# Will this change to a Trainium2 kernel pass its check?

The kernel runs 3 model parts in a row (gemma270, modernb, openelm) on the 8 cores of one Trainium2 chip. It is written with Tile and Bass and kept as a source tree under src/, which a build step joins into one file. The check builds it, runs it in the instruction-level simulator with the race detector on, and compares the outputs with a reference. The source before the change passes.

## The change

~~~diff
--- a/src/openelm/plan.py
+++ b/src/openelm/plan.py
@@ -55,8 +55,8 @@
         self.vals = past(k, "v_past")
         def rows(n, width):
             return plan("e_w" + n, [P, CH, width], groups(ins["openelm_w_" + n][:, :], EACH), view=grouped(EACH))
+        self.o = plan("e_wo", [P, QT, D], blocks(ins["openelm_w_o"][:, :]))
         self.q, self.k, self.v = rows("q", 768), rows("k", 192), rows("v", 192)
-        self.o = plan("e_wo", [P, QT, D], blocks(ins["openelm_w_o"][:, :]))
         self.gate, self.up = rows("gate", HIDDEN), rows("up", HIDDEN)
         down = ins["openelm_w_down"]
         self.down = plan("e_wdown", [P, HT - 1, D], blocks(down[: P * (HT - 1), :]))
--- a/src/schedule.py
+++ b/src/schedule.py
@@ -180,6 +180,7 @@
     store_y0(k)
     m_mlp.gate(k, w)
     k.stream.free(w.gate, w.up)
+    k.stream.send(2)
     m_mlp.down(k, w)
     k.stream.free(w.down)
 def store_y0(k):
@@ -201,7 +202,8 @@
     e_qkv.values(k, w)
     e_attn.score(k)
     e_attn.soft(k)
-    nc.sync.dma_start(k.outs[1][:, :], k.m.y1[:, :, :].rearrange("r p f -> (r p) f"))
+    for r in range(8):
+        nc.sync.dma_start(k.outs[1][64 * r : 64 * r + 64, :], k.m.y1[r, :, :])
     e_attn.mix(k, w)
     e_out.project(k, w)
     k.x.gather("every", (pl.every[:], pl.send[:], "R p f -> S p R f", {}))
~~~

## Review

The diff moves the e_wo plan ahead of e_wq, adds k.stream.send(2) after the m_mlp gate weights are freed, and splits the y1 store into eight transfers. Where are the stream's send and free defined, and which places in src call them or touch y1?

~~~text
$ grep -rnE 'stream\.|def send|def free|def plan|y1' src
src/modernb/plan.py:41:        self.y1 = k.nc.dram_tensor("y1_all", [8, OWN, D], BF16)
src/modernb/plan.py:44:        def plan(name, rows, cols, split=packed):
src/modernb/plan.py:45:            return k.stream.plan("m_w" + name, [P, rows // P, cols], split(k.ins["modernb_w_" + name][:, :]))
src/modernb/plan.py:49:        self.down = k.stream.plan("m_wdown", [P, HT, D], groups(k.ins["modernb_w_down"][:, :], EACH), view=grouped(EACH))
src/schedule.py:37:    return [t[:] for t in (*kept, m.own, m.halo, e.last, e.every, e.parts)] + [g.y0[:, :, :], m.y1[:, :, :]]
src/schedule.py:44:    k.stream.send(3)
src/schedule.py:84:    k.stream.free(w.k, w.v, w.q)
src/schedule.py:85:    k.stream.send(behind=[pl.keys[l][B], pl.vals[l][B]])
src/schedule.py:90:    k.stream.free(w.o)
src/schedule.py:91:    k.stream.send()
src/schedule.py:104:    k.stream.free(w.gate, w.up)
src/schedule.py:105:    k.stream.send(1 if l == 0 else 2)
src/schedule.py:113:    k.stream.free(w.down)
src/schedule.py:122:def send_kv(k, l, t, w):
src/schedule.py:157:    k.stream.send(behind=[k.m.own, k.m.halo])
src/schedule.py:169:    k.stream.free(w.k, w.q, w.v)
src/schedule.py:170:    k.stream.send()
src/schedule.py:178:    k.stream.free(w.o)
src/schedule.py:179:    k.stream.send()
src/schedule.py:182:    k.stream.free(w.gate, w.up)
src/schedule.py:184:    k.stream.free(w.down)
src/schedule.py:196:    k.x.gather("y1", (k.m.y1[:, :, :], k.m.rows[:], "R p f -> S R p f", {}))
src/schedule.py:197:    k.stream.send(behind=[pl.last])
src/schedule.py:204:    nc.sync.dma_start(k.outs[1][:, :], k.m.y1[:, :, :].rearrange("r p f -> (r p) f"))
src/gemma/plan.py:63:        def plan(name, rows, cols, each=None):
src/gemma/plan.py:66:            return k.stream.plan(f"g{layer}_{name}", shape, groups(src, each), view=grouped(each)) if each else k.stream.plan(f"g{layer}_{name}", shape, packed(src))
src/common/stream.py:14:    def plan(self, name, shape, src, rows=None, view=None):
src/common/stream.py:32:    def send(self, most=None, behind=()):
src/common/stream.py:50:    def free(self, *tensors):
src/common/exchange.py:2:SLOTS = ("g0a", "g0b", "g1a", "g1b", "hand", "y0a", "y0b", "last", "y1", "every", "parts")
src/openelm/plan.py:51:    return k.stream.plan("e_" + name, [P, PAIRS, KT * 64], src, rows=ROWS)
src/openelm/plan.py:54:        ins, plan = k.ins, k.stream.plan
~~~

The grep places plan, send and free in src/common/stream.py lines 14, 32 and 50, and the y1 gather and store at src/schedule.py lines 196 and 204. How does the stream place a planned weight in SBUF, on which queue does send issue it, and what does send require to be freed first?

~~~text
$ cat -n src/common/stream.py | sed -n '1,75p'
1	from src.common.arena import BF16
2	RING, PIECE, WINDOW = 8, 5 * 1024, 3
3	class Load:
4	    def __init__(self, tensor, dst, src, span):
5	        self.tensor, self.dst, self.src, self.span = tensor, dst, src, span
6	    def pieces(self):
7	        count = self.dst.shape[1]
8	        step = max(1, PIECE * count // (self.span.stop - self.span.start))
9	        return [slice(i, min(i + step, count)) for i in range(0, count, step)]
10	class Stream:
11	    def __init__(self, k):
12	        self.k, self.shelf, self.loads, self.sent, self.piece, self.live = k, k.arena.shelf["ring"], [], 0, 0, {}
13	        self.sems = [k.tc.alloc_semaphore(f"stream{i}") for i in range(RING)]
14	    def plan(self, name, shape, src, rows=None, view=None):
15	        size = 2
16	        for n in shape[1:]:
17	            size *= n
18	        if self.shelf.at + size > self.shelf.end:
19	            self.shelf.reopen()
20	        first = self.shelf.at
21	        tensor = self.shelf.put(name, shape, BF16)
22	        self.loads.append(Load(tensor, view(tensor[:]) if view else tensor[:rows], src, range(first, self.shelf.at)))
23	        return tensor
24	    def ready(self, most):
25	        out = []
26	        for load in self.loads[self.sent : self.sent + (most or len(self.loads))]:
27	            if any(load.span.start < other.stop and other.start < load.span.stop for other in self.live.values()):
28	                break
29	            self.live[load.tensor.name] = load.span
30	            out.append(load)
31	        return out
32	    def send(self, most=None, behind=()):
33	        nc, loads, table, under_way = self.k.nc, self.ready(most), {}, []
34	        if not loads:
35	            return
36	        with self.k.tc.tile_critical(name=f"stream{self.sent}", done=table):
37	            if behind:
38	                nc.sync.keepalive_nop([nc.sync.lower_ap(t[:]) for t in behind])
39	            for load in loads:
40	                for piece in load.pieces():
41	                    if len(under_way) >= WINDOW:
42	                        nc.sync.wait_ge(*under_way[-WINDOW])
43	                    sem = self.sems[self.piece % RING]
44	                    under_way.append((sem, 16 * sum(sem is other for other, _ in under_way) + 16))
45	                    nc.sync.dma_start(load.dst[:, piece], load.src[:, piece]).then_inc(sem, 16)
46	                    table[under_way[-1]] = [load.tensor[:]]
47	                    self.piece += 1
48	                self.sent += 1
49	            table[under_way[-1]].extend(t[:] for t in behind)
50	    def free(self, *tensors):
51	        for tensor in tensors:
52	            del self.live[tensor.name]
53	def packed(matrix, rows=128):
54	    return matrix.rearrange("(p c) n -> p c n", p=rows)
55	def blocks(matrix, rows=128):
56	    return matrix.rearrange("(c p) n -> p c n", p=rows)
57	def groups(matrix, each, rows=128):
58	    return matrix.rearrange("(c p e) n -> p c e n", p=rows, e=each)
59	def grouped(each):
60	    return lambda t: t.rearrange("p (c e) n -> p c e n", e=each)
~~~

The first grep listed the stream calls in src/schedule.py from line 44 to line 197, with the y1 store at line 204. In what order do lines 150 to 225 send, free and use the weights, and which e_ calls follow the new send and the moved plan?

~~~text
$ cat -n src/schedule.py | sed -n '150,225p'
150	    enter.hand(k, 4)
151	    enter.receive(k)
152	    for tokens, bank in ((a, 5), (b, 6)):
153	        rows.turn(k, tokens, bank)
154	        k.x.gather("y0" + tokens.g.name, (k.g.y0[:, tokens.g.first : tokens.g.first + tokens.n, :], tokens.rows[:], "R p f -> S R p f", {}))
155	    constants(k)
156	    beat(k, 3, 10)
157	    k.stream.send(behind=[k.m.own, k.m.halo])
158	    m_attn.clear(k)
159	    for n in (HALO, OWN):
160	        m_norm.stats(k, n)
161	    for n in (HALO, OWN):
162	        m_norm.center(k, n)
163	    m_norm.residual(k)
164	    m_qkv.keys(k, w)
165	    m_qkv.queries(k, w)
166	    m_qkv.values(k, w, 0)
167	    m_attn.score(k)
168	    m_qkv.values(k, w, 1)
169	    k.stream.free(w.k, w.q, w.v)
170	    k.stream.send()
171	    for i in range(3):
172	        m_attn.soft(k, i)
173	    beat(k, 0, 16)
174	    for i in range(3):
175	        m_attn.turn(k, i)
176	    m_attn.mix(k)
177	    m_out.project(k, w)
178	    k.stream.free(w.o)
179	    k.stream.send()
180	    store_y0(k)
181	    m_mlp.gate(k, w)
182	    k.stream.free(w.gate, w.up)
183	    m_mlp.down(k, w)
184	    k.stream.free(w.down)
185	def store_y0(k):
186	    for g in GROUPS:
187	        first, end = g.first // 2, (g.first + g.n) // 2
188	        for r in range(8):
189	            dst = k.outs[0][:, :].rearrange("(i r q) d -> r i q d", r=8, q=2)[r, first:end]
190	            k.nc.sync.dma_start(dst, k.g.y0[r, g.first : g.first + g.n, :].rearrange("(i q) d -> i q d", q=2))
191	def openelm(k):
192	    nc, pl, w = k.nc, k.e, k.ew
193	    k.x.scatter("last", (pl.last[:], k.m.rows[40:, :], "R (S b) f -> S (b R) f", {"b": 3}))
194	    for i in range(9):
195	        cache.transpose(k, k.kpast, i)
196	    k.x.gather("y1", (k.m.y1[:, :, :], k.m.rows[:], "R p f -> S R p f", {}))
197	    k.stream.send(behind=[pl.last])
198	    e_qkv.enter(k)
199	    e_qkv.project(k, w)
200	    e_qkv.turn(k)
201	    e_qkv.values(k, w)
202	    e_attn.score(k)
203	    e_attn.soft(k)
204	    nc.sync.dma_start(k.outs[1][:, :], k.m.y1[:, :, :].rearrange("r p f -> (r p) f"))
205	    e_attn.mix(k, w)
206	    e_out.project(k, w)
207	    k.x.gather("every", (pl.every[:], pl.send[:], "R p f -> S p R f", {}))
208	    e_mlp.gate(k, w)
209	    e_mlp.down(k, w)
210	    k.x.gather("parts", (pl.parts[:], pl.part[:], "R p f -> S p R f", {}))
211	    e_mlp.total(k)
212	    nc.sync.dma_start(k.outs[2][:, :], pl.rows[:])
~~~

Stream.plan places weights in sequence in the shelf named ring and reopens it at its end; ready stops at the first load overlapping a live span; the last send in schedule.py is line 197. What sizes and order do the e_ weights have in src/openelm/plan.py, and are other ring loads planned between them?

~~~text
$ cat -n src/openelm/plan.py | sed -n '1,75p'
1	from src.common.arena import F32, P
2	from src.common.gains import Gains
3	from src.common.stream import blocks, grouped, groups
4	from src.openelm.config import ALL, CH, COLS, D, EACH, HIDDEN, HT, KT, KV, NT, OWN, PAIRS, QT, ROWS, SENT
5	class Plan:
6	    def __init__(self, k):
7	        wire, work, side, const = (k.arena.shelf[n].put for n in ("wire", "work", "side", "const"))
8	        self.raw = side("e_raw", [ALL, 512], F32)
9	        self.pick = const("e_pick", [ALL, OWN])
10	        self.tail = const("e_tail", [1, P + KT * COLS])
11	        self.angles = side("e_angles", [2, 4, 32])
12	        self.turn = const("e_turn", [P, 2], F32)
13	        self.norm = Gains(k, "e_norm", ["openelm_g_a"], D, EACH, 0.0, D**0.5, "cache")
14	        self.norm2 = Gains(k, "e_norm2", ["openelm_g_m"], D, EACH, 0.0, D**0.5, "cache")
15	        self.qnorm = Gains(k, "e_qnorm", ["openelm_g_qn"], P, 1, 0.0, 8.0 * 0.125, "cache")
16	        self.knorm = Gains(k, "e_knorm", ["openelm_g_kn"], P, 1, 0.0, 8.0, "cache")
17	        k.arena.shelf["cache"].reopen()
18	        self.keys = k.arena.shelf["cache"].put("e_keys", [P, PAIRS, KT // 2, P])
19	        self.q2 = side("e_q2", [P, OWN, KV, 2, 4])
20	        self.last = wire("e_last", [ALL, 768])
21	        k.arena.shelf["work"].reopen()
22	        self.x = work("e_x", [P, CH, OWN], F32)
23	        self.sq = work("e_sq", [P, CH, OWN])
24	        self.rs = work("e_rs", [P, OWN], F32)
25	        self.xr = work("e_xr", [P, CH, OWN], F32)
26	        self.h = work("e_h", [P, CH, OWN])
27	        self.qk, self.qksq, self.q = (work("e_" + n, [P, NT, OWN]) for n in ("qk", "qksq", "q"))
28	        self.rqk, self.qt, self.qu = (work("e_" + n, [P, NT, OWN], F32) for n in ("rqk", "qt", "qu"))
29	        self.vt = work("e_vt", [P, 2, OWN])
30	        self.v = work("e_v", [OWN, KV, 2, 64])
31	        self.top = work("e_top", [ROWS + 1, COLS])
32	        self.m = work("e_m", [COLS, 1], F32)
33	        self.diag = work("e_diag", [COLS, COLS])
34	        self.low = work("e_low", [ROWS + 1, COLS], F32)
35	        self.soft = work("e_soft", [ROWS + 1, PAIRS, KT, 4], F32)
36	        self.p = work("e_p", [ROWS + 1, PAIRS, KT, 4])
37	        self.inv = work("e_inv", [P, COLS], F32)
38	        self.head = work("e_head", [P, OWN, KV, 4])
39	        self.mix = work("e_mix", [P, QT, OWN])
40	        self.x1 = work("e_x1", [P, CH, OWN], F32)
41	        self.send = work("e_send", [P, SENT], F32)
42	        self.every = wire("e_every", [P, 8, SENT], F32)
43	        self.gate = work("e_gate", [P, HT, ALL])
44	        self.hid = side("e_hid", [P, HT, ALL])
45	        self.part = work("e_part", [P, CH * ALL])
46	        self.parts = wire("e_parts", [P, 8, CH * ALL])
47	        self.y = work("e_y", [P, CH, ALL])
48	        self.rows = work("e_rows", [ALL, D])
49	def past(k, name):
50	    src = k.ins["openelm_" + name][:, :, :, :].rearrange("b k (p t) d -> p (b k) (t d)", p=ROWS)
51	    return k.stream.plan("e_" + name, [P, PAIRS, KT * 64], src, rows=ROWS)
52	class Weights:
53	    def __init__(self, k):
54	        ins, plan = k.ins, k.stream.plan
55	        self.vals = past(k, "v_past")
56	        def rows(n, width):
57	            return plan("e_w" + n, [P, CH, width], groups(ins["openelm_w_" + n][:, :], EACH), view=grouped(EACH))
58	        self.q, self.k, self.v = rows("q", 768), rows("k", 192), rows("v", 192)
59	        self.o = plan("e_wo", [P, QT, D], blocks(ins["openelm_w_o"][:, :]))
60	        self.gate, self.up = rows("gate", HIDDEN), rows("up", HIDDEN)
61	        down = ins["openelm_w_down"]
62	        self.down = plan("e_wdown", [P, HT - 1, D], blocks(down[: P * (HT - 1), :]))
63	        self.down2 = plan("e_wdown2", [P, 1, D], blocks(down[HIDDEN - P :, :]))
~~~

A send that finds loads ready issues them in a tile_critical section on the sync queue, and free only edits the live table. What are the shapes and the planning order of the modernb weights in src/modernb/plan.py lines 36 to 55, which precede or follow the e_ weights in the ring?

~~~text
$ cat -n src/modernb/plan.py | sed -n '1,55p'
1	from src.common.arena import BF16, F32, P
2	from src.common.gains import Gains
3	from src.common.stream import blocks, grouped, groups, packed
4	from src.modernb.config import ALL, CH, D, EACH, HALO, HT, OWN, PAIRS, RUNS
5	class Plan:
6	    def __init__(self, k):
7	        k.arena.shelf["work"].reopen()
8	        work, side, const, wire = (k.arena.shelf[n].put for n in ("work", "side", "const", "wire"))
9	        self.odd = side("m_odd", [P, 5, 80])
10	        self.hand = side("m_hand", [80, D])
11	        self.own, self.halo = wire("m_own", [OWN, D]), wire("m_halo", [HALO, D])
12	        self.raw = {OWN: self.own, HALO: self.halo}
13	        self.turns = {OWN: side("m_turns_own", [OWN, 2, P]), HALO: side("m_turns_halo", [HALO, 2, P])}
14	        self.cos, self.sin = side("m_cos", [P, ALL]), side("m_sin", [P, ALL])
15	        self.q = side("m_q", [P, PAIRS, P])
16	        self.band = const("m_band", [P, ALL])
17	        self.places = side("m_places", [P, 2 * ALL + 1], F32)
18	        self.norm = Gains(k, "m_norm", ["modernb_g_a"], D, CH, 0.0, 1.0, "cache")
19	        self.norm2 = Gains(k, "m_norm2", ["modernb_g_m"], D, CH, 0.0, D**0.5, "cache")
20	        self.stat = {OWN: work("m_stat_own", [OWN, 16], F32), HALO: work("m_stat_halo", [HALO, 16], F32)}
21	        self.flat = {OWN: work("m_flat_own", [OWN, D]), HALO: work("m_flat_halo", [HALO, D])}
22	        self.x = work("m_x", [P, CH, OWN], F32)
23	        self.h = work("m_h", [P, CH, ALL])
24	        self.kb, self.kt, self.ku = (work("m_" + n, [P, PAIRS, ALL]) for n in ("kb", "kt", "ku"))
25	        self.k = work("m_k", [P, PAIRS, ALL])
26	        self.qb, self.qt, self.qu = (work("m_" + n, [P, PAIRS, OWN]) for n in ("qb", "qt", "qu"))
27	        self.v = [work(f"m_v{i}", [P, D]) for i in range(2)]
28	        self.p = [work(f"m_p{i}", [P, 2, ALL]) for i in range(RUNS)]
29	        self.pt = [work(f"m_pt{i}", [P, PAIRS, P]) for i in range(2)]
30	        self.diag = [work(f"m_diag{i}", [P, 2, P]) for i in range(RUNS)]
31	        self.soft = [work(f"m_soft{i}", [P, 4, 2], F32) for i in range(RUNS)]
32	        self.mix = work("m_mix", [P, PAIRS, OWN])
33	        self.xb = work("m_xb", [P, CH, OWN])
34	        self.c, self.sq = work("m_c", [P, CH, OWN], F32), work("m_sq", [P, CH, OWN])
35	        self.cg, self.rs = work("m_cg", [P, CH, OWN], F32), work("m_rs", [P, OWN], F32)
36	        self.h2 = work("m_h2", [P, CH, OWN])
37	        self.gel = [work(f"m_gel{i}", [P, 3, OWN]) for i in range(2)]
38	        self.hid = work("m_hid", [P, HT, OWN])
39	        self.y = work("m_y", [P, CH, OWN])
40	        self.rows = work("m_rows", [OWN, D])
41	        self.y1 = k.nc.dram_tensor("y1_all", [8, OWN, D], BF16)
42	class Weights:
43	    def __init__(self, k):
44	        def plan(name, rows, cols, split=packed):
45	            return k.stream.plan("m_w" + name, [P, rows // P, cols], split(k.ins["modernb_w_" + name][:, :]))
46	        self.k, self.q, self.v = (plan(n, D, D) for n in "kqv")
47	        self.o = plan("o", D, D, blocks)
48	        self.gate, self.up = plan("gate", D, 1152), plan("up", D, 1152)
49	        self.down = k.stream.plan("m_wdown", [P, HT, D], groups(k.ins["modernb_w_down"][:, :], EACH), view=grouped(EACH))
~~~

Stream takes its room from k.arena.shelf["ring"], whose bounds the lines so far did not show. Where are the ring shelf's start and end, its put and reopen, and the constants P, D, QT, CH, HT, HIDDEN, EACH, PAIRS, KT and OWN set?

~~~text
$ grep -rnE 'ring|def put|def reopen|^[A-Z, ]*\b(P|D|QT|CH|HT|HIDDEN|EACH|PAIRS|KT|OWN)\b[A-Z, ]* = ' src
src/modernb/config.py:1:D, CH = 768, 6
src/modernb/config.py:2:PAIRS, RUNS = 6, 3
src/modernb/config.py:3:HT, EACH = 9, 3
src/modernb/config.py:5:OWN, HALO = 64, 128
src/gemma/config.py:1:D, CH = 640, 5
src/gemma/config.py:3:HT = 16
src/gemma/config.py:14:EACH = 4
src/common/arena.py:4:P = 128
src/common/arena.py:11:    "ring": (108 * 1024, 99 * 1024 + 512),
src/common/arena.py:19:    def reopen(self):
src/common/arena.py:21:    def put(self, name, shape, dtype=BF16):
src/common/stream.py:12:        self.k, self.shelf, self.loads, self.sent, self.piece, self.live = k, k.arena.shelf["ring"], [], 0, 0, {}
src/openelm/config.py:1:D, CH, EACH = 1536, 12, 4
src/openelm/config.py:2:OWN, ALL = 3, 24
src/openelm/config.py:3:QT, KV = 6, 3
src/openelm/config.py:5:ROWS, KT = 120, 8
src/openelm/config.py:6:PAIRS = OWN * KV
src/openelm/config.py:8:HIDDEN, HT = 448, 4
src/build.py:6:module's names by string (globals(), getattr on a module), assignments to another module's names.
~~~

The plan lines show e_wq and e_wo equal at 18432 bytes a partition, with e_wk and e_wv at 4608 each; src/common/arena.py line 11 gives the ring. What do put and reopen do with the offsets, and does reopen release or order tensors that held those bytes?

~~~text
$ cat -n src/common/arena.py | sed -n '1,50p'
1	from concourse import mybir
2	F32, BF16 = mybir.dt.float32, mybir.dt.bfloat16
3	WIDTH = {F32: 4, BF16: 2}
4	P = 128
5	MAP = {
6	    "const": (0, 4 * 1024),
7	    "wire": (4 * 1024, 32 * 1024),
8	    "work": (36 * 1024, 44 * 1024),
9	    "side": (80 * 1024, 18 * 1024),
10	    "cache": (98 * 1024, 10 * 1024),
11	    "ring": (108 * 1024, 99 * 1024 + 512),
12	}
13	PSUM = (2, 2, 1, 1, 1, 1)
14	class Shelf:
15	    def __init__(self, arena, name):
16	        self.arena, self.name = arena, name
17	        first, size = MAP[name]
18	        self.first, self.at, self.end = arena.base + first, arena.base + first, arena.base + first + size
19	    def reopen(self):
20	        self.at = self.first
21	    def put(self, name, shape, dtype=BF16):
22	        size = WIDTH[dtype]
23	        for n in shape[1:]:
24	            size *= n
25	        here = self.at
26	        self.at = here + (size + 31) // 32 * 32
27	        assert self.at <= self.end, f"shelf {self.name} is full at {name}: {self.at - self.end} bytes over"
28	        return self.arena.at(name, shape, dtype, here)
29	class Arena:
30	    def __init__(self, nc):
31	        self.nc = nc
32	        total = max(first + size for first, size in MAP.values())
33	        self.base = (nc.sbuf_base + 63) // 64 * 64
34	        nc.alloc_sbuf_tensor("slab", [P, self.base - nc.sbuf_base + total], mybir.dt.uint8)
35	        self.shelf = {name: Shelf(self, name) for name in MAP}
36	        self.bank = []
37	        for size in PSUM:
38	            tensor = nc.alloc_psum_tensor(f"psum{len(self.bank)}", [P, 512 * size], F32)
39	            self.bank += [Bank(tensor, i) for i in range(size)]
40	    def at(self, name, shape, dtype, offset):
41	        return self.nc.alloc_sbuf_tensor_at(name, list(shape), dtype, offset=offset)
42	class Bank:
43	    def __init__(self, psum, i):
44	        self.psum, self.first = psum, 512 * i
45	    def __getitem__(self, _):
46	        return self.psum[:]
47	def wide(bank, dims, at=0):
48	    return cut(bank.psum[:, bank.first + at :], dims)
49	def half(bank, dims):
50	    return cut(bank.psum[:, bank.first : bank.first + 512].bitcast(BF16), dims)
~~~

Ring offsets of the e_ weights depend on what is planned before them. In what order does src/schedule.py plan the three models and kpast, and which tensors does the list at line 37 keep?

~~~text
$ cat -n src/schedule.py | sed -n '1,60p'
1	from functools import partial
2	from src.common import consts, exchange, gains, matrices
3	from src.common.pulse import beat
4	from src.common.arena import Arena
5	from src.common.order import Lanes
6	from src.common.stream import Stream
7	from src.gemma import attn, gate, kv, load, norm, plan, proj, query, rows
8	from src.gemma.config import A, B, D, DOWN, ENTER, GROUPS, OUT
9	from src.modernb import attn as m_attn, enter, mlp as m_mlp, norm as m_norm, out as m_out, plan as m_plan, qkv as m_qkv
10	from src.modernb.config import HALO, OWN
11	from src.openelm import attn as e_attn, cache, mlp as e_mlp, out as e_out, plan as e_plan, qkv as e_qkv
12	class Kernel:
13	    def __init__(self, tc, ins, outs):
14	        self.tc, self.nc, self.ins, self.outs = tc, tc.nc, ins, outs
15	        self.arena, self.lanes = Arena(tc.nc), Lanes(tc)
16	        self.stream = Stream(self)
17	        self.c, self.sq = consts.Consts(self), matrices.Matrices(self)
18	        self.turn64 = self.sq.turn
19	        self.g = plan.Plan(self)
20	        self.gw = [plan.Weights(self, l) for l in range(2)]
21	        self.m, self.mw = m_plan.Plan(self), m_plan.Weights(self)
22	        self.kpast = e_plan.past(self, "k_past")
23	        self.e, self.ew = e_plan.Plan(self), e_plan.Weights(self)
24	def run(tc, ins, outs):
25	    with tc.manual_schedule():
26	        k = Kernel(tc, ins, outs)
27	        with exchange.open_all(tc, destinations(k)) as collective:
28	            k.x = exchange.Exchange(collective)
29	            start(k)
30	            for l in range(2):
31	                gemma(k, l)
32	            modernb(k)
33	            openelm(k)
34	def destinations(k):
35	    g, m, e = k.g, k.m, k.e
36	    kept = [t for l in range(2) for group in GROUPS for t in (g.keys[l][group], g.vals[l][group])]
37	    return [t[:] for t in (*kept, m.own, m.halo, e.last, e.every, e.parts)] + [g.y0[:, :, :], m.y1[:, :, :]]
38	def start(k):
39	    nc, pl, bank = k.nc, k.g, k.arena.bank
40	    pid = {queue: queue.partition_id() for queue in (nc.sync, nc.scalar)}
41	    load.rows(k, pl.tok[A], nc.sync, pid[nc.sync])
42	    load.rows(k, pl.tok[B], nc.scalar, pid[nc.scalar])
43	    load.small(k, nc.sync)
44	    k.stream.send(3)
45	    load.turns(k, pl.tok[A], nc.scalar, pid[nc.scalar])
46	    nc.scalar.preload_act_table_set("natural_log_exp_and_others")
47	    load.turns(k, pl.tok[B], nc.sync, pid[nc.sync])
48	    load.places(k, pid[nc.sync])
49	    matrices.load(k)
50	    enter.small(k, pid[nc.sync])
51	    cache.small(k)
52	    consts.build(k)
53	    for g in GROUPS:
54	        load.enter(k, pl.tok[g])
55	    gains.turn(k, pl.norm, bank[2])
56	    for g in GROUPS:
57	        norm.gained(k, "g0", pl.tok[g], pl.norm[0])
58	    beat(k, 3, 10)
59	    for g in GROUPS:
60	        norm.pre(k, "g0", pl.tok[g], (ENTER[g][2], 0))
~~~

The first grep put the gemma ring plans at src/gemma/plan.py lines 63 to 66. Which weights with which shapes are planned there, so that the ring position of the first modernb and openelm weights can be worked out?

~~~text
$ cat -n src/gemma/plan.py | sed -n '56,85p'
56	        self.causal = const("g_causal", [P, 256])
57	        self.places = k.arena.shelf["side"].put("g_places", [P, 257], F32)
58	        self.norm = Gains(k, "g_norm", ["gemma270_g_" + n for n in ("a", "a2", "m", "m2")], D, CH, 1.0, D**0.5)
59	        self.qnorm = Gains(k, "g_qnorm", ["gemma270_g_qn"], 256, 1, 0.0, 16.0 * 0.0625)
60	        self.knorm = Gains(k, "g_knorm", ["gemma270_g_kn"], 256, 1, 0.0, 16.0)
61	class Weights:
62	    def __init__(self, k, layer):
63	        def plan(name, rows, cols, each=None):
64	            src = k.ins["gemma270_w_" + name][layer, :, :]
65	            shape = [P, rows // P, cols]
66	            return k.stream.plan(f"g{layer}_{name}", shape, groups(src, each), view=grouped(each)) if each else k.stream.plan(f"g{layer}_{name}", shape, packed(src))
67	        self.k, self.v, self.q = plan("k", D, 256), plan("v", D, 256), plan("q", D, 1024)
68	        self.o = plan("o", 1024, D, HALVES)
69	        self.gate, self.up, self.down = plan("gate", D, 2048), plan("up", D, 2048), plan("down", 2048, D, EACH)
~~~

The plan lines place kpast at ring bytes 59904 to 69120; with e_wo first, e_wdown2 ends at 61440 and overlaps it, and no listed free names kpast. Which lines of src read the down2 weight and kpast, and is any of them a second load or live-table change?

~~~text
$ grep -rnE 'down2|kpast|\.live|\.loads|\.vals\b|w\.down\b' src
src/modernb/mlp.py:38:                mm = nc.tensor.matmul(y[:, m, :], w.down[:, i, m::CH], pl.hid[:, i, :], start=i == 0, stop=i == HT - 1)
src/modernb/mlp.py:45:        s.ends(pe=[w.down, pl.hid, pl.y, c.eye, by, br], dve=[pl.x, pl.y, pl.rows, by, br])
src/schedule.py:22:        self.kpast = e_plan.past(self, "k_past")
src/schedule.py:36:    kept = [t for l in range(2) for group in GROUPS for t in (g.keys[l][group], g.vals[l][group])]
src/schedule.py:85:    k.stream.send(behind=[pl.keys[l][B], pl.vals[l][B]])
src/schedule.py:113:    k.stream.free(w.down)
src/schedule.py:128:        (pl.vals[l][t.g][:], t.vs[:], "R (c p) f -> S (R p) c f", {"p": 16}),
src/schedule.py:184:    k.stream.free(w.down)
src/schedule.py:195:        cache.transpose(k, k.kpast, i)
src/gemma/proj.py:10:    pairs = [(w.down[:, i, :], t.hid[:, i, :]) for i in range(HT)]
src/gemma/proj.py:11:    project(k, f"g{l}_down_{t.g.name}{chunks[0]}", t, DOWN[t.g], pairs, [w.down, t.hid], chunks)
src/gemma/attn.py:74:    vals, pt, bank = pl.vals[l], pl.pt[b % 2], k.arena.bank[MIX]
src/gemma/plan.py:54:        self.vals = [{g: wire(f"g_vals{l}_{g.name}", [P, g.n // 16, 256]) for g in GROUPS} for l in range(2)]
src/common/stream.py:12:        self.k, self.shelf, self.loads, self.sent, self.piece, self.live = k, k.arena.shelf["ring"], [], 0, 0, {}
src/common/stream.py:22:        self.loads.append(Load(tensor, view(tensor[:]) if view else tensor[:rows], src, range(first, self.shelf.at)))
src/common/stream.py:26:        for load in self.loads[self.sent : self.sent + (most or len(self.loads))]:
src/common/stream.py:27:            if any(load.span.start < other.stop and other.start < load.span.stop for other in self.live.values()):
src/common/stream.py:29:            self.live[load.tensor.name] = load.span
src/common/stream.py:52:            del self.live[tensor.name]
src/openelm/mlp.py:34:                wt = (w.down[:, i] if i < HT - 1 else w.down2[:, 0])[:, columns(m, EACH)]
src/openelm/mlp.py:38:        s.ends(pe=[w.down, w.down2, pl.hid, bank], dve=[pl.part, bank])
src/openelm/attn.py:49:                mm = nc.tensor.matmul(out, w.vals[:n, i, 128 * t : 128 * t + 128], p, start=t == 0, stop=t == KT // 2 - 1)
src/openelm/attn.py:62:        s.ends(pe=[c.ones, fold, pl.p, w.vals, pl.head, bt, bm, bb], dve=[pl.inv, pl.head, pl.mix, bt, bm, bb])
src/openelm/plan.py:55:        self.vals = past(k, "v_past")
src/openelm/plan.py:63:        self.down2 = plan("e_wdown2", [P, 1, D], blocks(down[HIDDEN - P :, :]))
src/openelm/qkv.py:52:        new = w.vals[ROWS : ROWS + 1].rearrange("p (b k) e -> p b k e", k=KV)[:, :, :, 64 * KT - 128 :]
src/openelm/qkv.py:55:        s.ends(pe=[pl.vt, k.c.eye, bank], act=[bank, pl.v], load=[pl.v, w.vals])
~~~

Line 22 of src/schedule.py and Stream.ready together suggest that e_wdown2 is likely never loaded. What do the library sources do when a tensor is read that nothing wrote, or whose bytes were last written under another tensor?

~~~text
$ grep -rnE '[Uu]ninitiali[sz]ed|[Uu]nwritten|never written|not written|[Ss]tale|before (it is |being )?written|no writer|another tensor|poison|bad read' lib/concourse
(library or docs, not printed)
~~~

src/openelm/mlp.py line 34 reads down2, line 38 lists it in the section's ends, and its one planned load is src/openelm/plan.py line 63. Which library lines detect a read of bytes last written under another tensor?

~~~text
$ grep -rnE '[Rr]eads?\b.*\b(never|no write|nothing wrote|not yet written|unwritten|uninit\w*|stale|overwritten|other tensor|another tensor)|[Rr]ead[- ]before[- ]write|UninitializedRead|class \w*(Race|Uninit|Stale|Read)\w*(Error|Detector)' lib/concourse
(library or docs, not printed)
~~~

Line 462 of bass_interp_rust.pyi describes a default in which reading unwritten bytes or another tensor's bytes raises. That is the class of the e_wdown2 read at src/openelm/mlp.py line 34, since kpast blocks its load. Send(2) sync-queue order and the eight y1 stores remain open because their cross-engine waits were not read. Does the run confirm the bad read?

## Verdict

1. The change plans e_wo before e_wq, adds send(2) after the modernb gate weights are freed, and splits the y1 store.
2. Ring: 99·1024+512 = 101888 bytes. Gemma layers take 87040 each; layer 1 reopens at q and ends at 81920. Modernb k and q end at 100352; v reopens and m_wdown ends at 59904. kpast then holds 59904 to 69120, vals to 78336.
3. Before: e_wq ended at 96768, e_wk at 101376, and e_wv reopened at 0. e_wdown2 ended at 4608+18432+2·10752+9216+3072 = 56832, below kpast.
4. Now: e_wo ends at 96768, so e_wq reopens at 0. The end is 18432+2·4608+2·10752+9216+3072 = 61440. e_wdown2 spans 58368 to 61440 and meets kpast.
5. Stream.ready (stream.py 26-28) stops at a live overlap. The grep of stream calls over src shows no free of kpast and no send after schedule.py 197. That send stops before e_wdown2, so it is never loaded.
6. src/openelm/mlp.py 34 reads w.down2 in its last pass. Its bytes belong to kpast and older weights, so the read is bad; this weighs most.
7. Send(2) can reach e_wk and e_wv (18432 to 27648), over the freed gate. Its release wait and queue blocking stay open. The y1 slices cover 8·64 rows; their gather wait was not read and stays open.

Forecast: bad read.

## The check

~~~text
tile_stack_gemma270_modernb_openelm.py: 37 modules, 1747 lines
E   concourse.bass_interp.WorkerFailure: Worker process crashed during simulation: 1 (exit code 1), 2 (exit code 1), 3 (exit code 1), 4 (exit code 1), 5 (exit code 1), 6 (exit code 1), 7 (exit code 1), 8 (exit code 1)
E   Worker 1 raised RuntimeError: Attempt to read data for sbuf tensor timed_kernel/e_wdown2_310 (id: 221) accessed memory that's potentially conflicting with
E     - timed_kernel/m_wdown_253 (debug: Some(OpDebugInfo(OpDebugInfoData { op_name: None, tensorizer_id: None, filename: Some("tile_stack_gemma270_modernb_openelm.py"), lineno: Some(44), bass_funcname: Some("common_arena__Arena.at"), kernel_name: Some("test_tile_stack_gemma270_modernb_openelm:timed_kernel"), 
E    [len(self.mem_ids) = 221]
E   caused by RuntimeError: in instruction I-4963: OpDebugInfo(OpDebugInfoData { op_name: None, tensorizer_id: None, filename: Some("tile_stack_gemma270_modernb_openelm.py"), lineno: Some(1311), bass_funcname: Some("openelm_mlp__down"), kernel_name: Some("test_tile_stack_gemma270_modernb_openelm:timed_kernel"), 
E   (The other workers' errors are in this exception's `raised`, and on stderr.)
1 failed
~~~

## Finding the cause

The run confirms the bad read: e_wdown2 at instruction I-4963 in openelm_mlp__down still holds bytes of m_wdown, consistent with a load that was never sent. Which further lines of check.log name e_wdown2, kpast or another fault of the changed kernel?

~~~text
$ grep -rnE 'e_wdown2|e_k_past|RaceCondition|SemaphoreRace|potentially conflicting|uninitialized' check.log
33:RuntimeError: Attempt to read data for sbuf tensor timed_kernel/e_wdown2_310 (id: 221) accessed memory that's potentially conflicting with
53:RuntimeError: Attempt to read data for sbuf tensor timed_kernel/e_wdown2_310 (id: 221) accessed memory that's potentially conflicting with
73:RuntimeError: Attempt to read data for sbuf tensor timed_kernel/e_wdown2_310 (id: 221) accessed memory that's potentially conflicting with
93:RuntimeError: Attempt to read data for sbuf tensor timed_kernel/e_wdown2_310 (id: 221) accessed memory that's potentially conflicting with
113:RuntimeError: Attempt to read data for sbuf tensor timed_kernel/e_wdown2_310 (id: 221) accessed memory that's potentially conflicting with
133:RuntimeError: Attempt to read data for sbuf tensor timed_kernel/e_wdown2_310 (id: 221) accessed memory that's potentially conflicting with
153:RuntimeError: Attempt to read data for sbuf tensor timed_kernel/e_wdown2_310 (id: 221) accessed memory that's potentially conflicting with
173:RuntimeError: Attempt to read data for sbuf tensor timed_kernel/e_wdown2_310 (id: 221) accessed memory that's potentially conflicting with
190:E   Worker 1 raised RuntimeError: Attempt to read data for sbuf tensor timed_kernel/e_wdown2_310 (id: 221) accessed memory that's potentially conflicting with
~~~

The message names m_wdown beside e_wdown2, and line 180 onward of src/schedule.py runs m_mlp.gate before the new send(2). How does src/modernb/mlp.py declare the ends of w.gate, w.up and w.down, the reads that a later load over those bytes has to follow?

~~~text
$ cat -n src/modernb/mlp.py | sed -n '1,55p'
1	from concourse import mybir
2	from src.common.arena import half, wide
3	from src.common.order import Section
4	from src.modernb.config import CH, DOWN, EACH, GATE, HT, OWN, ROWS
5	ACT = mybir.ActivationFunctionType
6	ALU = mybir.AluOpType
7	def gate(k, w):
8	    nc, pl = k.nc, k.m
9	    banks = [k.arena.bank[i] for i in GATE]
10	    with Section(k, "m_gate") as s:
11	        nc.scalar.preload_act_table_set("gelu_apprx_tanh_and_others")
12	        made = []
13	        for i in range(3):
14	            gel, own = pl.gel[i % 2], banks[2 * (i % 2) : 2 * (i % 2) + 2]
15	            if i > 1:
16	                s.wait(nc.tensor, made[i - 2])
17	            for bank, wt in zip(own, (w.gate, w.up)):
18	                for j in range(3):
19	                    for ch in range(CH):
20	                        mm = nc.tensor.matmul(wide(bank, [3, OWN])[:, j, :], wt[:, ch, 384 * i + j : 384 * i + 384 : EACH], pl.h2[:, ch, :], start=ch == 0, stop=ch == CH - 1)
21	                if wt is w.gate:
22	                    s.wait(nc.scalar, s.pe(mm))
23	            upped = s.pe(mm)
24	            if i > 1:
25	                s.wait(nc.scalar, made[i - 2])
26	            gelled = s.act(nc.scalar.activation(gel[:], wide(own[0], [3, OWN]), ACT.Gelu_apprx_tanh))
27	            s.wait(nc.vector, upped, gelled)
28	            made.append(s.dve(nc.vector.tensor_tensor(pl.hid[:, 3 * i : 3 * i + 3, :], gel[:], wide(own[1], [3, OWN]), ALU.mult)))
29	        nc.scalar.preload_act_table_set("natural_log_exp_and_others")
30	        s.ends(pe=[w.gate, w.up, pl.h2, *banks], act=[banks[0], banks[2], *pl.gel], dve=[banks[1], banks[3], *pl.gel, pl.hid])
31	def down(k, w):
32	    nc, pl, c = k.nc, k.m, k.c
33	    by, br = (k.arena.bank[i] for i in (DOWN, ROWS))
34	    with Section(k, "m_down") as s:
35	        y, flat = wide(by, [CH, OWN]), half(br, [CH, 128])[:OWN]
36	        for m in range(CH):
37	            for i in range(HT):
38	                mm = nc.tensor.matmul(y[:, m, :], w.down[:, i, m::CH], pl.hid[:, i, :], start=i == 0, stop=i == HT - 1)
39	        s.wait(nc.vector, s.pe(mm))
40	        s.wait(nc.tensor, s.dve(nc.vector.tensor_tensor(pl.y[:], pl.x[:], y, ALU.add)))
41	        for ch in range(CH):
42	            mm = nc.tensor.transpose(flat[:, ch, :], pl.y[:, ch, :], c.ident())
43	        s.wait(nc.vector, s.pe(mm))
44	        s.dve(nc.vector.tensor_copy(pl.rows[:].rearrange("p (d c) -> p d c", c=CH), flat.rearrange("p c d -> p d c")))
45	        s.ends(pe=[w.down, pl.hid, pl.y, c.eye, by, br], dve=[pl.x, pl.y, pl.rows, by, br])
~~~

The gather calls at src/schedule.py lines 154 and 196 fill y0 and y1, and src/common/exchange.py appeared in the first grep at line 2. How does an exchange make later reads of y1 wait?

~~~text
$ cat -n src/common/exchange.py | sed -n '1,60p'
1	ALL = [list(range(8))]
2	SLOTS = ("g0a", "g0b", "g1a", "g1b", "hand", "y0a", "y0b", "last", "y1", "every", "parts")
3	class Exchange:
4	    def __init__(self, collective):
5	        self.c = collective
6	        self.slot = dict(zip(SLOTS, collective.sems))
7	    def gather(self, slot, *sends):
8	        self.share(slot, "repeat", sends)
9	    def scatter(self, slot, *sends):
10	        self.share(slot, "rearrange", sends)
11	    def share(self, slot, how, sends):
12	        sem = self.slot[slot]
13	        total = sum(self.c.remote_dma_broadcast_einops(dst, src, remote_sem=sem, sizes=sizes, **{how: pattern}) for dst, src, pattern, sizes in sends)
14	        self.c.wait_inc(sem, total, acquire=[dst for dst, _, _, _ in sends])
15	def open_all(tc, destinations):
16	    return tc.collective(replica_groups=ALL, shared_outs=destinations, sems=len(SLOTS))
~~~

An earlier grep showed lines 52 and 55 of src/openelm/qkv.py, both of which name w.vals. In what order does that file read w.q, w.k and w.v, and does it depend on their planned order or adjacency?

~~~text
$ cat -n src/openelm/qkv.py | sed -n '1,60p'
1	from concourse import mybir
2	from src.common import norms
3	from src.common.arena import half, wide
4	from src.common.order import Section
5	from src.openelm.config import CH, D, EACH, ENTER, EPS, KT, KV, NT, OWN, QKV, QT, ROWS, SUMS, SWAPPED, TURNED, VALS
6	ACT = mybir.ActivationFunctionType
7	ALU = mybir.AluOpType
8	def enter(k):
9	    nc, pl, c = k.nc, k.e, k.c
10	    bx, bs = (k.arena.bank[i] for i in ENTER)
11	    with Section(k, "e_enter") as s:
12	        px, total, every = wide(bx, [CH, OWN]), wide(bs, [OWN]), [128, CH, OWN]
13	        for ch in range(CH):
14	            j = ch % EACH
15	            for lo, first in {0: ((0, 0),), 1: ((0, 512), (64, 0)), 2: ((0, 256),)}[ch // EACH]:
16	                last = 768 if ch // EACH and first else 512 if ch // EACH == 0 else 256
17	                part = pl.last[:, first + j : last : EACH]
18	                mm = nc.tensor.matmul(px[lo : lo + part.shape[1], ch, :], part, pl.pick[:], start=True, stop=True)
19	        picked = s.pe(mm)
20	        s.wait(nc.scalar, picked)
21	        s.wait(nc.tensor, s.act(nc.scalar.activation(pl.sq[:], px, ACT.Square)))
22	        rooted = norms.root(k, s, pl.rs[:], total, c.eps(D, EPS), norms.sums(k, s, total, pl.sq))
23	        s.wait(nc.vector, rooted)
24	        s.wait(nc.vector, s.dve(nc.vector.tensor_tensor(pl.xr[:], px, pl.rs[:].unsqueeze(1).broadcast_to(every), ALU.mult)))
25	        nc.vector.tensor_tensor(pl.h[:], pl.xr[:], pl.norm[0].unsqueeze(2).broadcast_to(every), ALU.mult)
26	        s.dve(nc.vector.tensor_copy(pl.x[:], px))
27	        s.ends(pe=[pl.last, pl.pick, pl.sq, c.ones, bx, bs], act=[bx, bs, pl.sq, pl.rs, c.epsilon], dve=[bx, pl.x, pl.xr, pl.rs, pl.h, pl.norm.cols])
28	def project(k, w):
29	    nc, pl, bank = k.nc, k.e, k.arena.bank[QKV]
30	    with Section(k, "e_qkv") as s:
31	        pq = wide(bank, [NT + 2, OWN])
32	        for i in range(NT + 2):
33	            wt, at = (w.q, 128 * i) if i < QT else (w.k, 64 * (i - QT)) if i < NT else (w.v, 64 * (i - NT))
34	            for ch in range(CH):
35	                mm = nc.tensor.matmul(pq[:, i, :], wt[:, ch, at : at + 128], pl.h[:, ch, :], start=ch == 0, stop=ch == CH - 1)
36	        s.wait(nc.scalar, s.pe(mm))
37	        s.act(nc.scalar.activation(pl.qksq[:], pq[:, :NT, :], ACT.Square))
38	        nc.scalar.activation(pl.qk[:, :QT, :], pq[:, :QT, :], ACT.Copy, scale=pl.qnorm.cols[:, 0, :])
39	        nc.scalar.activation(pl.qk[:, QT:, :], pq[:, QT:NT, :], ACT.Copy, scale=pl.knorm.cols[:, 0, :])
40	        s.act(nc.scalar.copy(pl.vt[:], pq[:, NT:, :]))
41	        s.ends(pe=[w.q, w.k, w.v, pl.h, bank], act=[bank, pl.qk, pl.qksq, pl.vt, pl.qnorm.cols, pl.knorm.cols])
42	def values(k, w):
43	    nc, pl, bank = k.nc, k.e, k.arena.bank[VALS]
44	    with Section(k, "e_values") as s:
45	        rows = half(bank, [2, 128])[:OWN]
46	        for i in range(2):
47	            mm = nc.tensor.transpose(rows[:, i, :], pl.vt[:, i, :], k.c.ident())
48	        s.wait(nc.scalar, s.pe(mm))
49	        for kv, src in enumerate((rows[:, 0, :64], rows[:, 0, 64:], rows[:, 1, 64:])):
50	            valued = s.act(nc.scalar.copy(pl.v[:, kv], src.unsqueeze(1).broadcast_to([OWN, 2, 64])))
51	        s.wait(nc.scalar, valued)
52	        new = w.vals[ROWS : ROWS + 1].rearrange("p (b k) e -> p b k e", k=KV)[:, :, :, 64 * KT - 128 :]
53	        for b in range(OWN):
54	            s.load(nc.scalar.dma_start(new[:, b], pl.v[b : b + 1].rearrange("p k u d -> p k (u d)")))
55	        s.ends(pe=[pl.vt, k.c.eye, bank], act=[bank, pl.v], load=[pl.v, w.vals])
56	def turn(k):
57	    nc, pl, c, m = k.nc, k.e, k.c, k.sq
58	    bs, bt, bw = (k.arena.bank[i] for i in (SUMS, TURNED, SWAPPED))
59	    with Section(k, "e_turn") as s:
60	        total, rot, swapped = (wide(b, [NT, OWN]) for b in (bs, bt, bw))
~~~

The eight blocks of check.log name the read of e_wdown2. The qkv.py lines read q, k and v by name, so planned order does not matter to them; mlp.py declares gate and up ends before send(2). exchange.py gives y1 one acquire, and slice cover was not shown. Does planning e_wk right after e_wo get e_wdown2 loaded?

The read of e_wdown2 in openelm_mlp__down (src/openelm/mlp.py line 34) finds bytes of m_wdown because its load was never issued. The change plans e_wo first in src/openelm/plan.py, so e_wq, 18432 bytes, no longer fits behind 96768 in the ring of 101888 and reopens it at 0. The weights after it then end at 18432+4608+4608+10752+10752+9216+3072 = 61440, past 59904, where kpast starts. No free names kpast, so Stream.ready stops at e_wdown2 in the send at the start of openelm, the last send. Planning e_wk right after e_wo puts its 4608 bytes at 96768 to 101376, and e_wdown2 then ends at 56832, while e_wo stays first.

~~~diff
--- a/src/openelm/plan.py
+++ b/src/openelm/plan.py
@@ -56,7 +56,7 @@
         def rows(n, width):
             return plan("e_w" + n, [P, CH, width], groups(ins["openelm_w_" + n][:, :], EACH), view=grouped(EACH))
         self.o = plan("e_wo", [P, QT, D], blocks(ins["openelm_w_o"][:, :]))
-        self.q, self.k, self.v = rows("q", 768), rows("k", 192), rows("v", 192)
+        self.k, self.q, self.v = rows("k", 192), rows("q", 768), rows("v", 192)
         self.gate, self.up = rows("gate", HIDDEN), rows("up", HIDDEN)
         down = ins["openelm_w_down"]
         self.down = plan("e_wdown", [P, HT - 1, D], blocks(down[: P * (HT - 1), :]))
~~~

The check likely passes: e_wdown2 lies at 53760 to 56832, clear of kpast, so the send at the start of openelm reaches it. The new send(2) then likely loads e_wv and e_wgate over the freed gate and up bytes. The eight y1 stores are the part left less sure.

~~~text
tile_stack_gemma270_modernb_openelm.py: 37 modules, 1747 lines
Relative error of output 0 in the simulator: 5.856e-03
Relative error of output 1 in the simulator: 6.640e-03
Relative error of output 2 in the simulator: 7.022e-03
1 passed
~~~

## Why

In src/openelm/plan.py the change planned e_wo ahead of e_wq. e_wq then no longer fitted behind ring byte 96768, so Stream.plan reopened the ring at 0, and e_wdown2 came to 58368 to 61440, across kpast at 59904. No free names kpast, so by the code Stream.ready stopped at e_wdown2 in openelm's send, the last one, and its load was never issued. The run raised in openelm_mlp__down on e_wdown2, naming m_wdown, which had ended at 59904. Swapping only e_wk and e_wq in the plan passed, with send(2) and the eight y1 stores still in place, which ties the failure to the planned order.

In these runs the kernel passed where e_wdown2 ended at 56832, below the never-freed kpast, and failed where it ended at 61440.

Read before the verdict: src/common/stream.py:1-75, src/schedule.py:150-225, src/openelm/plan.py:1-75, src/modernb/plan.py:1-55, src/common/arena.py:1-50, src/schedule.py:1-60, src/gemma/plan.py:56-85.
